# Will this change to a Trainium2 kernel pass its check?

The kernel runs 3 model parts in a row (bertl, olmo1, exaone) on the 8 cores of one Trainium2 chip. It is written with Tile and Bass and kept as a source tree under src/, which a build step joins into one file. The check builds it, runs it in the instruction-level simulator with the race detector on, and compares the outputs with a reference. The source before the change passes.

## The change

~~~diff
--- a/src/bertl/load.py
+++ b/src/bertl/load.py
@@ -10,15 +10,16 @@
     ins = inputs(cx)
     tokens = ins["x"].rearrange("(j p) d -> j p d", p=P)
     for j in range(SEGMENTS * TILES):
-        cx.stream.load(f"b_x.{j}", tokens[j])
+        cx.stream.load(f"b_x.{j}", tokens[j], short=False)
         if j == TILES - 1:
             for n in "qkv":
-                cx.stream.load(f"b_w{n}", rows(ins[f"w_{n}"], KD))
+                cx.stream.load(f"b_w{n}", rows(ins[f"w_{n}"], KD), short=False)
             columns(cx, "b_qvec16", VEC, {n: ins[n] for n in ("b_q", "b_k", "b_v")})
     columns(cx, "b_fvec16", VEC, {n: ins[n] for n in ("b_up", "g_a", "b_a")})
 def o_weights(cx):
     ins = inputs(cx)
-    cx.stream.load("b_wo", ins["w_o"].rearrange("(r p) n -> p r n", p=P))
+    blocks = ins["w_o"].rearrange("(r p) n -> r p n", p=P)
+    cx.stream.load("b_wo", *[((slice(None), r), blocks[r]) for r in range(CORES)])
     for n in ("g_a", "b_a", "g_m", "b_m"):
         cx.stream.load("b_" + n.replace("_", ""), ins[n].partition_broadcast(MINE))
 def ffn_weights(cx):
--- a/src/common/stream.py
+++ b/src/common/stream.py
@@ -22,7 +22,7 @@
             self.pace(section)
             for part in parts:
                 at, src = part if isinstance(part, tuple) else ((slice(None),), part)
-                self.cx.nc.sync.dma_start(out=t[at], in_=src, max_dma_last_dim=SHORT if self.paced and short else None).then_inc(sem, 16)
+                self.cx.nc.sync.dma_start(out=t[at], in_=src, max_dma_last_dim=SHORT if short else None).then_inc(sem, 16)
         return t
 def columns(cx, name, at, vecs):
     parts = []
--- a/src/olmo1/finish.py
+++ b/src/olmo1/finish.py
@@ -17,7 +17,7 @@
             nc.vector.tensor_tensor(y1_in(cx, j)[:OWN, at], bank[:], cx.t["o_rows"][:, j - 1, at], ALU.add)
         else:
             y1 = cx.arena.slot("o_sum")[:OWN, :]
-            (nc.vector.tensor_copy, nc.scalar.copy)[n % 2](y1, bank[:])
+            nc.scalar.copy(y1, bank[:])
             cx.ex.gather(cx.y1[:, :, at], y1, "R i n -> S R i n")
     if j:
         tile = y1_in(cx, j)
--- a/src/schedule.py
+++ b/src/schedule.py
@@ -47,8 +47,8 @@
     warm(cx, 7)
     consts.build(cx)
     b_load.first(cx)
+    b_load.o_weights(cx)
     o_load.qkv_weights(cx)
-    b_load.o_weights(cx)
     b_load.ffn_weights(cx)
     o_load.tables(cx)
     o_load.vectors(cx)
@@ -94,7 +94,7 @@
     f0, n0 = b_finish.run(cx, 0), o_entry.norm(cx, 0)
     cx.enter("d1")
     d1 = b_ffn.down(cx, 1, ("act", "act"))
-    for stage in (f0, d1, f0, n0, d1, d1, n0):
+    for stage in (f0, d1, f0, n0, d1, n0, d1):
         lead(stage, 1)
     cx.enter("qa")
     qkv0 = o_entry.qkv(cx, 0)
@@ -103,9 +103,10 @@
     o_load.gate_weights(cx, 1)
     lead(qkv0, 6)
     f1, n1 = b_finish.run(cx, 1), o_entry.norm(cx, 1)
-    lead(f1, 2)
+    lead(f1, 1)
+    drain(qkv0)
+    lead(f1, 1)
     lead(n1, 1)
-    drain(qkv0)
     cx.enter("qb")
     a0 = o_attention.run(cx, (0,))
     lead(a0, 1)
@@ -181,7 +182,7 @@
     yield from wait(2)
     for stage in (e_oproj.norm, e_ffn.gate, e_ffn.down):
         yield from stage(cx)
-    yield from wait(3)
+    yield from wait(4)
     yield from e_ffn.finish(cx)
 def wait(pieces):
     for _ in range(pieces):
~~~

## Review

The diff reorders startup loads, the lead and drain calls around sections d1, qa and qb, and a wait count in src/schedule.py. This look asks what order the schedule sets around the startup loads.

~~~text
$ cat -n src/schedule.py | sed -n '1,80p'
1	from contextlib import ExitStack
2	from src.bertl import attention as b_attention
3	from src.bertl import ffn as b_ffn
4	from src.bertl import finish as b_finish
5	from src.bertl import load as b_load
6	from src.bertl import oproj as b_oproj
7	from src.bertl import plan as b_plan
8	from src.bertl import qkv as b_qkv
9	from src.common import act, consts, exchange, inbox
10	from src.common.context import Ctx
11	from src.common.dims import BF16, CORES, ENG
12	from src.common.matmul import warm
13	from src.common.order import drain, lead, some, weave
14	from src.exaone import attention as e_attention
15	from src.exaone import ffn as e_ffn
16	from src.exaone import keys as e_keys
17	from src.exaone import load as e_load
18	from src.exaone import oproj as e_oproj
19	from src.exaone import plan as e_plan
20	from src.exaone import qkv as e_qkv
21	from src.olmo1 import attention as o_attention
22	from src.olmo1 import entry as o_entry
23	from src.olmo1 import ffn as o_ffn
24	from src.olmo1 import finish as o_finish
25	from src.olmo1 import load as o_load
26	from src.olmo1 import norm as o_norm
27	from src.olmo1 import plan as o_plan
28	STAGES = ["start", "q0", "q1", "a1", "u0", "d0", "u1", "d1", "qa", "qb", "ab", "ga", "da", "gb0", "gb1", "gb2", "gb3", "db", "tail"]
29	RINGS = {"mm": [0, 1, 2], "up": [0, 1, 2, 5], "ln": [3, 4], "pv": [5], "sc": [3, 4], "tp": [6, 7], "l3": [5, 6, 7]}
30	IN_ORDER = {ENG.PE, ENG.Activation, ENG.DVE, ENG.Pool, ENG.SP}
31	def plan():
32	    return inbox.plan("start", "tail") + consts.plan("start", "tail") + b_plan.buffers() + o_plan.buffers() + e_plan.buffers()
33	def run(tc, ins, outs):
34	    with ExitStack() as stack:
35	        cx = Ctx(tc, ins, outs, stack, plan(), STAGES, RINGS)
36	        cx.y0 = [tc.nc.dram_tensor(f"y0_{s}", [CORES, 48, 1024], BF16) for s in range(2)]
37	        cx.y1 = tc.nc.dram_tensor("y1_0", [CORES, 16, 2048], BF16)
38	        drams = [d[:, :, :] for d in [*cx.y0, cx.y1]]
39	        stack.enter_context(exchange.opened(cx, inbox.SIZES, drams, 80))
40	        stack.enter_context(tc.manual_schedule(engines=IN_ORDER))
41	        first_layer(cx)
42	        second_layer(cx)
43	        both_last(cx)
44	def first_layer(cx):
45	    scalar, vector = cx.nc.scalar.copy, cx.nc.vector.tensor_copy
46	    act.want(cx, act.EXP)
47	    warm(cx, 7)
48	    consts.build(cx)
49	    b_load.first(cx)
50	    o_load.qkv_weights(cx)
51	    b_load.o_weights(cx)
52	    b_load.ffn_weights(cx)
53	    o_load.tables(cx)
54	    o_load.vectors(cx)
55	    cx.core = cx.nc.gpsimd.partition_id()
56	    b_load.residuals(cx, 0)
57	    b_load.residuals(cx, 1)
58	    consts.build_mine(cx)
59	    o_load.constants(cx)
60	    cx.enter("q0")
61	    qkv0 = b_qkv.run(cx, 0)
62	    lead(qkv0, 3)
63	    b_load.vectors(cx, "qvec", vector)
64	    drain(qkv0)
65	    cx.enter("q1")
66	    weave(b_attention.run(cx, 0), b_qkv.run(cx, 1))
67	    cx.enter("a1")
68	    drain(b_attention.run(cx, 1))
69	    b_load.vectors(cx, "fvec", scalar)
70	    drain(b_oproj.project(cx, 0))
71	    norm0, project1, norm1 = b_oproj.finish(cx, 0), b_oproj.project(cx, 1), b_oproj.finish(cx, 1)
72	    lead(norm0, 1)
73	    drain(o_load.turn_tables(cx))
74	    cx.enter("u0")
75	    drain(norm0, project1)
76	    lead(norm1, 1)
77	    fold = o_load.fold_qkv_weights(cx)
78	    scalar(cx.new("o_vec")[:], cx.t["o_vec16"][:])
79	    lead(fold, 2)
80	    up0 = b_ffn.up(cx, 0)
~~~

Those lines showed first_layer's load order up to u0 and the manual_schedule of line 40; lead and drain come from src/common/order.py, not yet opened. This look, at the next two hunks of src/schedule.py, asks what stands around the d1 tuple and the qkv0 drain.

~~~text
$ cat -n src/schedule.py | sed -n '80,159p'
80	    up0 = b_ffn.up(cx, 0)
81	    lead(up0, 2)
82	    drain(norm1)
83	    lead(up0, 2)
84	    o_load.gate_weights(cx, 0)
85	    drain(up0)
86	    cx.enter("d0")
87	    weave(b_ffn.down(cx, 0, ("dve", "act")), some(fold, 3))
88	    cx.enter("u1")
89	    up1 = b_ffn.up(cx, 1)
90	    weave(some(up1, 3), fold)
91	    drain(b_oproj.residual(cx, 0), b_oproj.residual(cx, 1), up1)
92	    act.want(cx, act.EXP)
93	def second_layer(cx):
94	    f0, n0 = b_finish.run(cx, 0), o_entry.norm(cx, 0)
95	    cx.enter("d1")
96	    d1 = b_ffn.down(cx, 1, ("act", "act"))
97	    for stage in (f0, d1, f0, n0, d1, d1, n0):
98	        lead(stage, 1)
99	    cx.enter("qa")
100	    qkv0 = o_entry.qkv(cx, 0)
101	    lead(qkv0, 1)
102	    o_load.o_weights(cx)
103	    o_load.gate_weights(cx, 1)
104	    lead(qkv0, 6)
105	    f1, n1 = b_finish.run(cx, 1), o_entry.norm(cx, 1)
106	    lead(f1, 2)
107	    lead(n1, 1)
108	    drain(qkv0)
109	    cx.enter("qb")
110	    a0 = o_attention.run(cx, (0,))
111	    lead(a0, 1)
112	    drain(n1, a0)
113	    qkv1, norm0 = o_entry.qkv(cx, 1), o_norm.run(cx, 0)
114	    lead(qkv1, 4)
115	    o_load.gate_weights(cx, 2)
116	    o_load.gate_weights(cx, 3)
117	    lead(qkv1, 2)
118	    lead(norm0, 2)
119	    drain(qkv1, norm0)
120	    cx.enter("ab")
121	    o_load.down_weights(cx, 0)
122	    a123, g0 = o_attention.run(cx, (1, 2, 3)), o_ffn.gate(cx, 0, ["ab", "ga", "ga", "ga"])
123	    lead(a123, 7)
124	    for _ in range(3):
125	        lead(g0, 1)
126	        lead(a123, 1)
127	    lead(g0, 1)
128	    cx.enter("ga")
129	    o_load.down_weights(cx, 1)
130	    e_load.past(cx, "k")
131	    lead(g0, 8)
132	    n1 = o_norm.run(cx, 1)
133	    lead(n1, 3)
134	    drain(g0, n1)
135	    e_load.vectors(cx)
136	    e_load.tables(cx)
137	    e_load.constants(cx)
138	def both_last(cx):
139	    cx.enter("da")
140	    d0, keys = o_ffn.down(cx, 0), e_keys.turn(cx)
141	    lead(d0, 2)
142	    weave(keys, d0)
143	    cx.enter("gb0")
144	    e_load.qkv_weights(cx)
145	    weave(second_group(cx), third_layer(cx))
146	    o_finish.store(cx, 3)
147	def second_group(cx):
148	    slots = ["gb0", "gb1", "gb2", "gb3"]
149	    gate = o_ffn.gate(cx, 1, slots)
150	    for s in range(4):
151	        for _ in range(4):
152	            next(gate)
153	            yield
154	        loads = {0: [lambda: e_load.past(cx, "v")], 1: [lambda: e_load.o_weights(cx)], 2: [lambda: e_load.gate_weights(cx, "gate")]}
155	        cx.enter((slots + ["db"])[s + 1])
156	        for load in loads.get(s, []):
157	            load()
158	        if s == 1:
159	            yield from o_finish.run(cx, 0)
~~~

The diff changes wait(3) to wait(4) before e_ffn.finish near the end of src/schedule.py. This look asks how wait yields and what it is woven with.

~~~text
$ cat -n src/schedule.py | sed -n '160,200p'
160	        if s < 2:
161	            b_finish.output(cx, s)
162	        if s == 2:
163	            o_finish.rows(cx)
164	    drain(gate)
165	    e_load.gate_weights(cx, "up")
166	    e_load.down_weights(cx)
167	    for s in range(2):
168	        b_finish.store(cx, s)
169	    o_finish.store(cx, 0)
170	    for j in (1, 2, 3):
171	        yield from o_ffn.down(cx, j)
172	        if j > 1:
173	            yield from o_finish.run(cx, j - 1)
174	            o_finish.store(cx, j - 1)
175	    cx.enter("tail")
176	    yield from o_finish.run(cx, 3)
177	def third_layer(cx):
178	    yield from wait(5)
179	    for stage in (e_qkv.run, e_attention.run, e_oproj.project):
180	        yield from stage(cx)
181	    yield from wait(2)
182	    for stage in (e_oproj.norm, e_ffn.gate, e_ffn.down):
183	        yield from stage(cx)
184	    yield from wait(3)
185	    yield from e_ffn.finish(cx)
186	def wait(pieces):
187	    for _ in range(pieces):
188	        yield
~~~

The diff drops the self.paced condition from the DMA split in src/common/stream.py. This look asks how load, pace, paced, SHORT and the semaphore of each section are defined.

~~~text
$ cat -n src/common/stream.py | sed -n '1,60p'
1	from concourse import mybir
2	from src.common.dims import P
3	RING = 12
4	SHORT = 512
5	def rows(ap, k):
6	    return ap.rearrange("(p k) n -> p k n", p=P, k=k)
7	class Stream:
8	    def __init__(self, cx):
9	        self.cx, self.turn, self.paced = cx, 0, None
10	        self.sems = [cx.tc.alloc_semaphore(f"load{i}") for i in range(RING)]
11	    def pace(self, section):
12	        if self.cx.last_pe is not None and self.paced is not self.cx.last_pe:
13	            self.paced = self.cx.last_pe
14	            info = mybir.DependencyInfo(mybir.DependencyClass.Sync, mybir.DependencyReason.DATA)
15	            ins = self.paced.ins if hasattr(self.paced, "then_inc") else self.paced
16	            self.cx.tc.add_manual_dep(section, ins.name, info, reason="pace")
17	    def load(self, name, *parts, short=True):
18	        t = self.cx.t[name] if name in self.cx.t else self.cx.new(name)
19	        sem = self.sems[self.turn % RING]
20	        self.turn += 1
21	        with self.cx.tc.tile_critical(name="load_" + name.replace(".", "_"), done={(sem, 16 * len(parts)): [t[:]]}) as section:
22	            self.pace(section)
23	            for part in parts:
24	                at, src = part if isinstance(part, tuple) else ((slice(None),), part)
25	                self.cx.nc.sync.dma_start(out=t[at], in_=src, max_dma_last_dim=SHORT if self.paced and short else None).then_inc(sem, 16)
26	        return t
27	def columns(cx, name, at, vecs):
28	    parts = []
29	    for n, vec in vecs.items():
30	        k = vec.shape[0] // P
31	        parts.append(((slice(None), slice(at[n], at[n] + k)), vec.rearrange("(p k) -> p k", p=P)))
32	    return cx.stream.load(name, *parts)
~~~

The schedule shows f0, d1 and n0 led in the changed tuple. wait(3) sits in third_layer, woven with second_group. stream.py shows 12 semaphores used in turn, and done counts 16 per part, so eight parts give b_wo 128. Open hazards: ring reuse after the load swap, DMA splits, f1 after qkv0, n0 before d1, o_sum on ACT, exchange order under wait(4). This look asks what b_finish.run does per step.

~~~text
$ cat -n src/bertl/finish.py | sed -n '1,60p'
1	from src.bertl.config import EPS, HALF, MINE, TILES
2	from src.bertl.plan import part_in
3	from src.common.consts import fold_window
4	from src.common.dims import CORES, OWN
5	from src.common.matmul import accumulate_chunks, side_by_side
6	from src.common.norms import Layer
7	def run(cx, s):
8	    t = cx.t
9	    norm, banks = Layer(cx, f"b_n2.{s}"), side_by_side(cx, "ln", MINE, 2)
10	    halves = [slice(n * HALF, (n + 1) * HALF) for n in range(2)]
11	    steps = [(t["resid"][:], lambda n: t[f"b_x1.{s}"][:, halves[n]])]
12	    steps += [(fold_window(cx, j, MINE), lambda n, j=j: part_in(cx, s, j)[:, halves[n]]) for j in range(TILES)]
13	    accumulate_chunks(cx, banks, steps)
14	    for bank in banks:
15	        norm.feed(bank)
16	    yield
17	    norm.close(EPS)
18	    z, y0 = cx.new(f"b_z.{s}"), cx.new(f"b_y0.{s}")
19	    for at, bank in zip(halves, banks):
20	        norm.centre(z[:, at], bank, t["b_gm"][:, at])
21	    for at in halves:
22	        norm.scale(y0[:, at], z[:, at], t["b_bm"][:, at])
23	    yield
24	def output(cx, s):
25	    cx.ex.gather(cx.y0[s][:, :, :], cx.t[f"b_y0.{s}"][:], "R p n -> S R p n")
26	def store(cx, s):
27	    out = cx.outs[0].rearrange("(s j r i) n -> s j r i n", s=2, r=CORES, i=OWN)
28	    for j in range(TILES):
29	        cx.nc.sync.dma_start(out=out[s, j], in_=cx.y0[s][:, OWN * j : OWN * (j + 1), :])
~~~

b_finish.run takes its two accumulators from the ln ring through side_by_side, line 29 of schedule.py maps ln and sc to 3 and 4, and the accumulators stay live past the yield of line 16 until norm.centre. With lead(f1, 1) before drain(qkv0), qkv0's rest runs while they are held. Arising from the qkv0 calls: which rings does o_entry.qkv take, and in which steps?

~~~text
$ cat -n src/olmo1/entry.py | sed -n '1,80p'
1	from src.common.dims import ALU, CORES, OWN, P
2	from src.common.matmul import accumulate, flip
3	from src.common.norms import Layer
4	from src.common.softmax import turn
5	from src.olmo1.config import E, EPS, GROUPS, HEADS, KHALF, SCALE, own, span
6	from src.olmo1.plan import ROWS, normed_in
7	def norm(cx, g):
8	    nc, x = cx.nc, cx.t[f"b_y0.{g}"]
9	    norm = Layer(cx, f"o_n1.{g}")
10	    for i in range(2):
11	        norm.feed(x[:, i * 512 : (i + 1) * 512])
12	    norm.close(EPS)
13	    n, nT = cx.new(f"o_n.{g}"), cx.new(f"o_nT.{g}")
14	    norm.norm(n[:], x[:])
15	    yield
16	    def out(bank, k0, c):
17	        nc.vector.tensor_copy(nT[:, k0 : k0 + c, :], bank[:, :, ROWS - own(g) :])
18	        cx.ex.gather(normed_in(cx, g, k0 // c), nT[:, k0 : k0 + c, :], "R p k t -> S p R k t")
19	    flip(cx, n, KHALF, ROWS, out, group=KHALF // 2)
20	    yield
21	def by_sender(ap):
22	    return ap.rearrange("p (j r i) -> p r j i", r=CORES, i=OWN)
23	def gathered(ap):
24	    return ap.rearrange("p (r j i) -> p r j i", r=CORES, i=OWN)
25	def qkv(cx, g):
26	    nc, t, at = cx.nc, cx.t, span(g)
27	    if g == 0:
28	        for n in ("o_qT", "o_kT", "o_v"):
29	            cx.new(n)
30	    width = at.stop - at.start
31	    late = []
32	    for h in range(HEADS):
33	        banks = [cx.bank("up", [P, width]) for _ in "qkv"]
34	        for half in range(2):
35	            every = normed_in(cx, g, half)
36	            for part, (n, scale) in enumerate((("o_qT", SCALE), ("o_kT", 1.0), ("o_v", 1.0))):
37	                cols = slice((part * HEADS + h) * E, (part * HEADS + h + 1) * E)
38	                pairs = [(t["o_wqkv"][:, half * KHALF // 2 + k, cols], every[:, :, k, :]) for k in range(KHALF // 2)]
39	                accumulate(cx, banks[part][:], pairs, first=half == 0, last=half == 1)
40	                if half:
41	                    raw = cx.arena.slot("o_raw")[:, :width]
42	                    nc.scalar.mul(by_sender(raw), gathered(banks[part]), scale)
43	                    late.append((n, raw, h))
44	                yield
45	                if len(late) > 1:
46	                    place(cx, g, *late.pop(0))
47	    place(cx, g, *late.pop(0))
48	    yield
49	def place(cx, g, n, raw, h):
50	    t, at = cx.t, span(g)
51	    if n == "o_v":
52	        tiles = slice(GROUPS[g][0], GROUPS[g][-1] + 1)
53	        turn(cx, raw, t[n][:, tiles, h * E : (h + 1) * E], len(GROUPS[g]), cx.nc.scalar.copy)
54	    else:
55	        rotate(cx, raw, t[n][:, h, at], at)
56	def rotate(cx, raw, dst, at):
57	    v, t = cx.nc.vector, cx.t
58	    width = at.stop - at.start
59	    turned, scaled = (cx.arena.slot(n)[:, :width] for n in ("o_turn", "o_scaled"))
60	    swapped = cx.bank("sc", [P, width])
61	    cx.nc.tensor.matmul(swapped[:], t["o_swap"][:], raw, start=True, stop=True)
62	    v.tensor_tensor(scaled, raw, t["o_cos"][:, at], ALU.mult)
63	    v.tensor_tensor(turned, swapped[:], t["o_sin"][:, at], ALU.mult)
64	    v.tensor_tensor(dst, scaled, turned, ALU.add)
~~~

qkv takes up banks (0, 1, 2, 5), and place calls rotate, which takes an sc bank (3 or 4) for q and k. f1's ln accumulators from its first step may still be live there. This look, from cx.bank and side_by_side, asks where each bank ring is drawn, freed or defined across src, with the value of HEADS.

~~~text
$ grep -rnE 'def bank|def side_by_side|def lead|def drain|cx\.bank\(|side_by_side\(|rings|HEADS =|HEADS, |tile_release|\.release|\.free\(' src
src/olmo1/norm.py:15:        banks = side_by_side(cx, ("tp", "mm")[g], rows, per)
src/olmo1/config.py:5:HEADS = 2
src/olmo1/plan.py:4:from src.olmo1.config import D, GROUPS, HALF, HEADS, KD, KF, KHALF, QKV, SLICES, T, TILES, own
src/olmo1/plan.py:14:        bf("o_wo", (HEADS, D), "qa", "ab"),
src/olmo1/plan.py:24:        bf("o_qT", (HEADS, T), "qa", "ab"),
src/olmo1/plan.py:25:        bf("o_kT", (HEADS, T), "qa", "ab"),
src/olmo1/plan.py:30:        *ring(bf, "o_mix", 2, (HEADS, P), "qb", "ab"),
src/olmo1/finish.py:14:        bank = cx.bank("mm", [OWN, 512])
src/olmo1/attention.py:10:        live[i, h] = scores = cx.bank("sc", [P, (i + 1) * P])
src/olmo1/attention.py:28:            live[i] = cx.bank("pv", [P, HEADS, P])
src/olmo1/attention.py:44:        cx.pipe.copy("project", ("dve", "act")[n % 2], cx.bank("mm", [P, 512]), pairs, part[:], [mix, cx.t["o_wo"]], part)
src/olmo1/ffn.py:22:            cx.pipe.run(f"gate_{n}", engine, cx.bank("mm", [P, width]), pairs, evacuate, [w, *hidden_tiles(cx, g)], results)
src/olmo1/ffn.py:37:        cx.pipe.copy("down", ("dve", "act")[n % 2], cx.bank("mm", [P, 512]), pairs, part[:], used, part)
src/olmo1/load.py:4:from src.olmo1.config import E, HALF, HEADS, KD, KF, KHALF, SLICES, TILES
src/olmo1/load.py:23:        bank = cx.bank("tp", [P, TILES, P], dtype=src.dtype)
src/olmo1/entry.py:5:from src.olmo1.config import E, EPS, GROUPS, HEADS, KHALF, SCALE, own, span
src/olmo1/entry.py:33:        banks = [cx.bank("up", [P, width]) for _ in "qkv"]
src/olmo1/entry.py:60:    swapped = cx.bank("sc", [P, width])
src/bertl/finish.py:9:    norm, banks = Layer(cx, f"b_n2.{s}"), side_by_side(cx, "ln", MINE, 2)
src/bertl/attention.py:10:    mix, out = cx.new(f"b_mix.{s}"), cx.bank("pv", [P, N])
src/bertl/attention.py:14:        live[h, i] = scores = cx.bank("sc", [P, N])
src/bertl/ffn.py:9:    banks = [cx.bank("up", [P, N]) for _ in range(KF)]
src/bertl/ffn.py:38:            cx.pipe.copy("down", engines[n], cx.bank("mm", [P, HALF]), pairs, part[:], used, part)
src/bertl/qkv.py:14:        bank = cx.bank("mm", [P, N])
src/bertl/qkv.py:18:    bank = cx.bank("mm", [P, TILES, P])
src/bertl/oproj.py:8:    cx.live["b_ln", s] = norm, banks = Layer(cx, f"b_n1.{s}"), side_by_side(cx, "mm", MINE, 2)
src/common/arena.py:44:    def __init__(self, tc, stack, bufs, stages, rings):
src/common/arena.py:51:        self.rings, self.turn, self.count = rings, dict.fromkeys(rings, 0), 0
src/common/arena.py:68:    def bank(self, role, shape, dtype=F32):
src/common/arena.py:69:        ring = self.rings[role]
src/common/order.py:1:def drain(*stages):
src/common/order.py:9:def lead(stage, pieces):
src/common/matmul.py:7:def side_by_side(cx, role, rows, chunks):
src/common/matmul.py:11:        bank = cx.bank(role, [P, 512])
src/common/matmul.py:21:    bank = cx.bank("mm", [P, 512])
src/common/matmul.py:29:        bank = cx.bank("tp", [P, per, tokens], dtype=BF16)
src/common/context.py:12:    def __init__(self, tc, ins, outs, stack, bufs, stages, rings):
src/common/context.py:16:        self.arena = Arena(tc, stack, bufs, stages, rings)
src/common/context.py:22:    def bank(self, role, shape, **kw):
src/common/softmax.py:11:    bank = cx.bank("tp", [P, blocks, P], dtype=BF16)
(63 lines in all)
~~~

The grep puts HEADS at 2, so qkv(0) has thirteen yields; seven are led earlier, and head 1's two rotate calls fall in drain(qkv0), after f1's first step has drawn from the ln ring. Arena in src/common/arena.py owns the rings. This look asks how bank reuses a ring slot, and how slot handles o_sum.

~~~text
$ cat -n src/common/arena.py | sed -n '1,80p'
1	from dataclasses import dataclass
2	from src.common.dims import BF16, F32, P
3	SBUF_BYTES = 212480
4	BANK_BYTES = 2048
5	ALIGN = 64
6	POWERS = (0.25, 0.5, 0.75, 1, 1.25, 1.5, 2, 3)
7	@dataclass
8	class Buf:
9	    name: str
10	    free: tuple
11	    dtype: object
12	    first: str
13	    last: str
14	    parts: int = P
15	    offset: int = -1
16	    @property
17	    def nbytes(self):
18	        n = 4 if self.dtype == F32 else 2
19	        for d in self.free:
20	            n *= d
21	        return -(-n // ALIGN) * ALIGN
22	def pack(bufs, stages):
23	    at = {s: i for i, s in enumerate(stages)}
24	    life = lambda b: at[b.last] - at[b.first] + 1
25	    tries = [fit(sorted(bufs, key=lambda b: -(b.nbytes**p) * life(b) ** q), at) for p in POWERS for q in (0, *POWERS)]
26	    top, offsets = min(tries, key=lambda x: x[0])
27	    for b in bufs:
28	        b.offset = offsets[b.name]
29	    return top
30	def fit(order, at):
31	    placed, offsets = [], {}
32	    for b in order:
33	        lo, hi = at[b.first], at[b.last]
34	        assert lo <= hi, b.name
35	        pos = 0
36	        for start, end in sorted((s, e) for s, e, first, last in placed if first <= hi and lo <= last):
37	            if pos + b.nbytes <= start:
38	                break
39	            pos = max(pos, end)
40	        offsets[b.name] = pos
41	        placed.append((pos, pos + b.nbytes, lo, hi))
42	    return max(end for _, end, _, _ in placed), offsets
43	class Arena:
44	    def __init__(self, tc, stack, bufs, stages, rings):
45	        self.plan = {b.name: b for b in bufs}
46	        assert len(self.plan) == len(bufs), "two buffers of one name"
47	        used = pack(bufs, stages)
48	        assert used <= SBUF_BYTES, f"the plan needs {used} bytes a partition"
49	        self.sbuf = stack.enter_context(tc.sbuf_pool(name="arena", bufs=1))
50	        self.psum = stack.enter_context(tc.psum_pool(name="banks", bufs=1))
51	        self.rings, self.turn, self.count = rings, dict.fromkeys(rings, 0), 0
52	        self.stages, self.stage = stages, 0
53	    def enter(self, stage):
54	        assert self.stages.index(stage) >= self.stage, stage
55	        self.stage = self.stages.index(stage)
56	    def alive(self, name):
57	        b = self.plan[name]
58	        assert self.stages.index(b.first) <= self.stage <= self.stages.index(b.last), (name, self.stages[self.stage])
59	        return b
60	    def new(self, name):
61	        b = self.alive(name)
62	        return self.sbuf.tile([b.parts, *b.free], b.dtype, offset=b.offset, name=name)
63	    def slot(self, name):
64	        turn = self.turn.setdefault(name, 0)
65	        self.turn[name] += 1
66	        count = sum(n.rpartition(".")[0] == name for n in self.plan)
67	        return self.new(f"{name}.{turn % count}")
68	    def bank(self, role, shape, dtype=F32):
69	        ring = self.rings[role]
70	        at = ring[self.turn[role] % len(ring)]
71	        self.turn[role] += 1
72	        self.count += 1
73	        size = 4 if dtype == F32 else 2
74	        for d in shape[1:]:
75	            size *= d
76	        assert size <= BANK_BYTES, shape
77	        return self.psum.tile(shape, dtype, offset=at * BANK_BYTES, name=f"{role}{self.count}")
78	def ring(make, name, slots, *rest):
79	    return [make(f"{name}.{i}", *rest) for i in range(slots)]
80	def bf(name, free, first, last, parts=P):
~~~

Arena.bank places a PSUM tile by turn at offset bank times 2048 with no check of who is live; slot names o_sum.i by turn. A late rotate may overlay what f1 holds in the ln ring unless the library waits. From Layer in the finish.py imports, this look asks which engines and operands feed, close and centre use.

~~~text
$ cat -n src/common/norms.py | sed -n '1,60p'
1	from src.common.act import activation
2	from src.common.arena import f32
3	from src.common.dims import ACT, ALU
4	def plan(name, rows, chunks, first, last):
5	    return [f32(f"{name}_bn", (chunks, 6), first, last, rows), f32(f"{name}_st", (5,), first, last, rows)]
6	def inverse_root(cx, out, var):
7	    activation(cx, out, var, ACT.Ln)
8	    activation(cx, out, out, ACT.Exp, scale=-0.5)
9	class Layer:
10	    def __init__(self, cx, name):
11	        self.cx, self.bn, self.st, self.fed = cx, cx.new(f"{name}_bn"), cx.new(f"{name}_st"), 0
12	    def feed(self, chunk):
13	        self.cx.nc.vector.bn_stats(self.bn[:, self.fed, :], chunk)
14	        self.fed += 1
15	    def close(self, eps):
16	        v, st = self.cx.nc.vector, self.st
17	        v.bn_aggr(st[:, 0:2], self.bn[:])
18	        v.tensor_scalar(st[:, 2:3], st[:, 1:2], eps, None, ALU.add)
19	        inverse_root(self.cx, st[:, 3:4], st[:, 2:3])
20	    def centre(self, out, chunk, gain):
21	        self.cx.nc.vector.scalar_tensor_tensor(out, chunk, self.st[:, 0:1], gain, ALU.subtract, ALU.mult)
22	    def scale(self, out, chunk, bias):
23	        self.cx.nc.vector.scalar_tensor_tensor(out, chunk, self.st[:, 3:4], bias, ALU.mult, ALU.add)
24	    def norm(self, out, chunk):
25	        self.cx.nc.vector.tensor_scalar(out, chunk, self.st[:, 0:1], self.st[:, 3:4], ALU.subtract, ALU.mult)
26	    def shift(self):
27	        v, st = self.cx.nc.vector, self.st
28	        v.scalar_tensor_tensor(st[:, 4:5], st[:, 0:1], -1.0, st[:, 3:4], ALU.mult, ALU.mult)
29	    def norm_act(self, out, chunk):
30	        self.cx.nc.scalar.activation(out, chunk, ACT.Identity, bias=self.st[:, 4:5], scale=self.st[:, 3:4])
~~~

centre is a DVE instruction reading f1's accumulators, and rotate's turned is a DVE instruction reading its own bank, emitted earlier under the change. The pivot is library behaviour: in lib/concourse, does a tile at an overlapping offset wait for the older tile's last use, or is late use of the older tile refused?

~~~text
$ grep -rnE '[Dd]eadlock|released|overlapping|manual_schedule|use.after|stale' lib/concourse/tile.py
(library or docs, not printed)
~~~

The grep of tile.py did not settle it; the closest hits are line 93, which mentions slot state and a scheduling deadlock, and line 2724, which tests whether a pool is released. The documents may settle the offset case: what does docs/ say of a PSUM or SBUF tile given an explicit offset over an older tile still in use?

~~~text
$ grep -rnE 'offset=.*(tile|pool)|tile.*offset=|overlap.*(tile|slot|release)|(tile|slot).*(overlap|released|last use|last read)|release.*(last|cycle)|deadlock' docs
(library or docs, not printed)
~~~

The grep pointed to docs/trainium-docs/programming-models/02-tile.md, lines 48 to 61: offset tiles may overlap, and Tile adds a wait before a newer tile's first write. That look did not show the case of a later read of the older tile. What do lines 44 to 72 say of a read of the older tile emitted after that write?

~~~text
$ cat -n docs/trainium-docs/programming-models/02-tile.md | sed -n '44,72p'
(library or docs, not printed)
~~~

Line 48 of 02-tile.md gives the wait: for tiles placed with offset=, a first write waits for the last use of the tiles written before it on the same bytes. Line 62 says that, where two such tiles share bytes, one instruction with its input in the one and its output in the other stops the compile; it does not speak of a loop over several instructions. The f1 accumulators therefore likely decide. The d1, load, o_sum and wait(4) hazards are not fully closed by read lines. Does the check stop on a cycle of waits?

## Verdict

1. The change puts drain(qkv0) between the first and second steps of f1 (schedule.py 106-108). Before, both steps of f1 came first.
2. b_finish.run(1) accumulates into PSUM drawn from the ln ring, feeds the statistics and yields (finish.py 9-16). ln is banks 3 and 4 (schedule.py 29). The last use, centre, follows that yield (line 20) and runs on DVE (norms.py 21).
3. HEADS is 2, so qkv(0) has thirteen yields. Seven are led before f1; the drain therefore covers head 1's q and k. place calls rotate for both (entry.py 55), and each takes an sc bank, again 3 or 4 (entry.py 60). Arena.bank places by offset without a liveness check (arena.py 68-77).
4. For tiles placed with offset=, Tile makes a newer tile's first write wait for the last use of the older tile on its bytes. A swap matmul (entry.py 61) on the bytes of f1's accumulators thus waits for centre.
5. The DVE order is manual (schedule.py 30, 40). turned (entry.py 63) reads swapped and stands ahead of centre, so centre waits for turned, turned for the matmul and the matmul for centre. The cycle closes; the old order emitted centre first.
6. Open: the load ring and SHORT splits, where done counts 16 per part (stream.py 21); the order of n0's gather and d1; o_sum on ACT; wait(4). Each weighs less than the cycle, which likely stops the build first.

Forecast: deadlock.

## The check

~~~text
tile_stack_bertl_olmo1_exaone.py: 41 modules, 1578 lines
E   concourse.bass_interp.DeadlockException: Deadlock detected!
E   Tile sc86_1345 (needed by I-1346, InstMatmult from src/olmo1/entry.py:61) is waiting for a slot of tag 'offset=8192 bytes=2048 bufs=1 align_bytes=32' of pool 'banks' (bufs=1); all of that tag's slots are held by ln83_1296.
E   If the tiles on a line above must be live at the same time, raise bufs= for their tag or give some of them another tag.
E   If tiles on the same bytes must be live at the same time, give one of them other bytes, for example with offset= or a larger ring window.
Core 0 deadlocked waiting for tile slot sc86_1345 (space=PSUM, bytes=262144, tag=Some("offset=8192 bytes=2048 bufs=1 align_bytes=32_banks_98")) in I-1346
(cores stuck: [0]; every core's waits and its program are in check.log)
1 failed
~~~

## Finding the cause

The check stopped on a cycle: sc86 at entry.py line 61 waits for bank 4 at offset 8192, held by ln83. A cure may put part of qkv0, before head 1's rotate calls, between f1's steps. That part calls turn, imported from src/common/softmax.py. Which banks and engines does turn use?

~~~text
$ cat -n src/common/softmax.py | sed -n '1,40p'
1	from src.common.act import activation
2	from src.common.dims import ACT, ALU, AX, BF16, P
3	def exp(cx, scores, prob, col):
4	    cx.nc.vector.tensor_reduce(col[:, 0:1], scores, AX.X, ALU.max, negate=True)
5	    activation(cx, prob, scores, ACT.Exp, bias=col[:, 0:1], accum_out=col[:, 1:2])
6	def divide(cx, out, prob, col):
7	    v = cx.nc.vector
8	    v.reciprocal(col[:, 2:3], col[:, 1:2])
9	    v.tensor_scalar(out, prob, col[:, 2:3], None, ALU.mult)
10	def turn(cx, prob, dst, blocks, copy):
11	    bank = cx.bank("tp", [P, blocks, P], dtype=BF16)
12	    for b in range(blocks):
13	        cx.nc.tensor.transpose(bank[:, b, :], prob[:, b * P : (b + 1) * P], cx.t["ident"][:])
14	    copy(dst, bank[:])
~~~

turn takes a tp bank (6 or 7), with transposes on the tensor engine and the copy that its caller passes, which entry.py line 53 sets to scalar.copy; it touches neither bank 3 nor 4. A patch counts yields with lead. Does lead in src/common/order.py advance exactly the given number, and does drain finish a partly led generator?

~~~text
$ cat -n src/common/order.py | sed -n '1,30p'
1	def drain(*stages):
2	    for s in stages:
3	        for _ in s:
4	            pass
5	def weave(*stages):
6	    left = list(stages)
7	    while left:
8	        left = [s for s in left if next(s, left) is not left]
9	def lead(stage, pieces):
10	    for _ in range(pieces):
11	        next(stage, None)
12	def some(stage, pieces):
13	    for _ in range(pieces):
14	        yield next(stage, None)
15	def pipeline(units, *phases):
16	    last = max(lag for lag, _ in phases)
17	    for step in range(len(units) + last):
18	        for lag, phase in phases:
19	            if 0 <= step - lag < len(units):
20	                phase(*units[step - lag])
21	        yield
~~~

order.py showed that lead advances qkv0 the number given while qkv0 has that many yields left, and drain finishes a partly led generator. After yields 8 to 11 of qkv(0), head 0's v has been placed and head 1's first rotate has not been emitted. Does the kernel pass with those four pieces between f1's steps, and the remainder after centre?

The message names sc86, first written by the matmul of entry.py line 61, waiting for bank 4 (offset 8192), held by ln83. ln83 is an ln tile that f1's first step fills; centre, in f1's second step (finish.py lines 17-20), still has to read it. The change's drain(qkv0) between those two steps emits head 1's q and k rotate calls there, and RINGS on schedule.py line 29 gives ln and sc the same banks 3 and 4. The matmul waits for centre on DVE, centre stands behind rotate's turned on DVE, and turned waits for the matmul. Seven yields of qkv(0) are led earlier; four more reach the point just before head 1's first rotate, since entry.py calls place on resuming after a yield.

~~~diff
--- a/src/schedule.py
+++ b/src/schedule.py
@@ -104,9 +104,10 @@
     lead(qkv0, 6)
     f1, n1 = b_finish.run(cx, 1), o_entry.norm(cx, 1)
     lead(f1, 1)
-    drain(qkv0)
+    lead(qkv0, 4)
     lead(f1, 1)
     lead(n1, 1)
+    drain(qkv0)
     cx.enter("qb")
     a0 = o_attention.run(cx, (0,))
     lead(a0, 1)
~~~

The cycle on bank 4 should be gone, because both rotate calls of head 1 now follow centre, and the four pieces between f1's steps use up and tp banks. The kernel likely passes; the load order, SHORT splits, o_sum on ACT and wait(4) remain unproven.

~~~text
tile_stack_bertl_olmo1_exaone.py: 41 modules, 1579 lines
Relative error of output 0 in the simulator: 4.131e-03
Relative error of output 1 in the simulator: 7.411e-03
Relative error of output 2 in the simulator: 1.084e-02
1 passed
~~~

The fix was run again with one part left out at a time (lines of the changed kernel):
- src/schedule.py:107: needed; without it: E   concourse.bass_interp.DeadlockException: Deadlock detected!
- src/schedule.py:110: needed; without it: E   concourse.bass_interp.WorkerFailure: Worker process crashed during simulation: 1 (exit code 1), 2 (exit code 1), 3 (exit code 1), 5 (exit code 1), 6 (exit code 1), 7 (exit code 1), 8 (exit code 1)

## Why

The changed src/schedule.py drained qkv0 between f1's two steps. The first step fills ln83 on bank 4; centre, in the second (src/bertl/finish.py line 20), reads it on DVE. RINGS gives ln and sc the same banks, 3 and 4. The message shows a rotate matmul (src/olmo1/entry.py line 61) waiting with sc86 for the bank that ln83 held. Rotate's DVE read of sc86 stood ahead of centre, so the build deadlocked. The patch moved both rotate calls of head 1 behind centre, left the other hunks in place, and passed; with its part at line 107 left out, a deadlock came back. No run moved only one of the two calls.

In these runs, head 1's rotate calls emitted between f1's bank filling and its centre deadlocked the build, while the versions that emitted them after centre passed.

Read before the verdict: src/schedule.py:1-80, src/schedule.py:80-159, src/schedule.py:160-200, src/common/stream.py:1-60, src/bertl/finish.py:1-60, src/olmo1/entry.py:1-80, src/common/arena.py:1-80, src/common/norms.py:1-60, docs/trainium-docs/programming-models/02-tile.md:44-72.
